# Will this change to a Trainium2 kernel pass its check?

The kernel runs 4 model parts in a row (deberta, vae, musicgen, opt350) on the 8 cores of one Trainium2 chip. It is written with Tile and Bass and kept as a source tree under src/, which a build step joins into one file. The check builds it, runs it in the instruction-level simulator with the race detector on, and compares the outputs with a reference. The source before the change passes.

## The change

~~~diff
--- a/src/deberta/finish.py
+++ b/src/deberta/finish.py
@@ -2,10 +2,10 @@
 from src.common.norm import affine, layer_norm
 from src.common.pe import turn
 from src.deberta import config as c
-def run(kit, work):
+def run(kit):
     nc, par = kit.nc, kit.d_params
     v, vb = kit.kept["d_sum"], kit.kept["d_sumb"]
-    layer_norm(kit, v[:], vb[:], c.EPS, "d_rstd", (0, 1), work)
+    layer_norm(kit, v[:], vb[:], c.EPS, "d_rstd", (0, 1))
     y0T = kit.sb("y0T", [c.KT, c.OWN])
     affine(kit, [y0T], v, par, "g_m", "b_m")
 def by_rows(kit):
--- a/src/deberta/merge.py
+++ b/src/deberta/merge.py
@@ -2,6 +2,7 @@
 from src.common.norm import affine, layer_norm
 from src.common.pe import chain
 from src.deberta import config as c
+from src.musicgen.loads import biases
 def run(kit):
     nc, par = kit.nc, kit.d_params
     send, recv = kit.sb("d_send", [8, c.OWN]), kit.sb("d_recv", [8, c.OWN])
@@ -15,7 +16,7 @@
             kit.stream.hold(last)
         nc.vector.scalar_tensor_tensor(out=v[:, m, :], in0=acc[:], scalar=par.col("b_o", m), in1=own[:, m, :], op0=ALU.add, op1=ALU.add)
         nc.scalar.copy(vb[:, m, :], v[:, m, :])
-    layer_norm(kit, v[:], vb[:], c.EPS, "d_rstd", (4, 5))
+    layer_norm(kit, v[:], vb[:], c.EPS, "d_rstd", (4, 5), biases)
     x1, x1f = kit.sb("d_x1", [c.KT, c.OWN]), kit.sb("d_x1f", [c.KT, c.OWN], F32)
     affine(kit, [x1, x1f], v, par, "g_a", "b_a")
 
--- a/src/musicgen/loads.py
+++ b/src/musicgen/loads.py
@@ -53,5 +53,5 @@
     for w, gain in (("q", "g_a"), ("k", "g_a"), ("v", "g_a"), ("cq", "g_c"), ("up", "g_m")):
         for k in range(c.KT):
             tile = kit.kept[f"m_w{w}"][:, k, :]
-            kit.nc.gpsimd.tensor_scalar(out=tile, in0=tile, scalar1=kit.m_params.col(gain, k), scalar2=None, op0=ALU.mult)
+            kit.nc.vector.tensor_scalar(out=tile, in0=tile, scalar1=kit.m_params.col(gain, k), scalar2=None, op0=ALU.mult)
 
--- a/src/musicgen/plan.py
+++ b/src/musicgen/plan.py
@@ -4,21 +4,21 @@
 PLAN = [
     span("m_rows", 256, "d_tokens", "m_self"),
     span("m_cols", 4 * 48, "d_tokens", "v_attend"),
-    span("m_mask", 512, "d_feed", "m_self"),
-    *(span(f"m_w{n}", HEADS, "d_feed", "m_self") for n in "qkv"),
+    span("m_mask", 512, "d_attend", "m_self"),
+    *(span(f"m_w{n}", HEADS, "d_attend", "m_self") for n in "qkv"),
     span("m_wo", c.KT * ALL, "v_conv1", "m_cross"),
-    span("m_wcq", HEADS, "d_feed", "m_cross"),
-    span("m_wck", 2 * c.MT * 128, "d_feed", "m_self"),
-    span("m_wcv", 2 * c.MT * 128, "d_feed", "m_self"),
-    span("m_mem", 2 * c.MEM, "d_feed", "m_self"),
+    span("m_wcq", HEADS, "d_attend", "m_cross"),
+    span("m_wck", 2 * c.MT * 128, "d_attend", "m_self"),
+    span("m_wcv", 2 * c.MT * 128, "d_attend", "m_self"),
+    span("m_mem", 2 * c.MEM, "d_attend", "m_self"),
     span("m_memT", 2 * c.MEM, "m_self", "m_self"),
     span("m_ckT", 256, "m_self", "m_cross"),
     span("m_cv", 256, "m_self", "m_cross"),
     span("m_wco", c.KT * ALL, "v_conv2", "m_feed"),
-    span("m_wup", 2 * c.KT * c.HID, "d_feed", "m_feed"),
+    span("m_wup", 2 * c.KT * c.HID, "d_attend", "m_feed"),
     span("m_wdn", 2 * 32 * 128, "v_attend", "o_merge"),
-    span("m_b16", 64, "d_finish", "v_conv1"),
-    span("m_bias", 32, "d_finish", "m_feed"),
+    span("m_b16", 64, "d_merge", "d_feed"),
+    span("m_bias", 32, "d_merge", "m_feed"),
     span("m_x", 2 * ALL, "m_self", "o_merge"),
     span("m_xb", ALL, "m_cross", "m_feed"),
     span("m_c", ALL, "m_self", "m_feed"),
--- a/src/schedule.py
+++ b/src/schedule.py
@@ -38,8 +38,7 @@
     for params in (kit.v_params, kit.m_params, kit.o_params):
         params.turn(7)
 def by_hand(kit):
-    d_finish.run(kit, m_loads.biases)
-    m_loads.gains(kit)
+    d_finish.run(kit)
     v_conv.first(kit, v_fold.wait_1, v_fold.normed_1, v_fold.conv_1)
     m_loads.second(kit)
     v_conv.second(kit, v_fold.wait_2, v_fold.normed_2, v_fold.conv_2)
@@ -74,8 +73,8 @@
         kit.tables.ln_exp()
         kit.consts = consts.Consts(kit)
         for step in (
-            d_loads.early, d_tokens.run, d_loads.columns, d_loads.late, late_consts, v_loads.params, m_loads.params, o_loads.params,
-            d_project.run, d_attend.run, d_merge.run, v_loads.weights, m_loads.first, d_feed.run, turn_params,
+            d_loads.early, d_tokens.run, d_loads.columns, d_loads.late, m_loads.first, late_consts, v_loads.params, m_loads.params,
+            o_loads.params, d_project.run, d_attend.run, turn_params, d_merge.run, v_loads.weights, d_feed.run, m_loads.gains,
         ):
             step(kit)
         engine = mybir.EngineType
~~~

## Review

The change moves MusicGen loads, gains and biases earlier and shifts their spans. This read asks how src/schedule.py orders the steps before the change, and which steps stand around m_loads.first, gains and turn_params.

~~~text
$ cat -n src/schedule.py | sed -n '1,80p'
1	from contextlib import ExitStack
2	from concourse import mybir
3	from src.common import consts
4	from src.common.arena import Arena
5	from src.common.exchange import Exchange
6	from src.common.kit import Kit
7	from src.common.stream import Stream
8	from src.common.tables import Tables
9	from src.deberta import attend as d_attend
10	from src.deberta import feed as d_feed
11	from src.deberta import finish as d_finish
12	from src.deberta import loads as d_loads
13	from src.deberta import merge as d_merge
14	from src.deberta import plan as d_plan
15	from src.deberta import project as d_project
16	from src.deberta import tokens as d_tokens
17	from src.musicgen import attend as m_attend
18	from src.musicgen import feed as m_feed
19	from src.musicgen import finish as m_finish
20	from src.musicgen import loads as m_loads
21	from src.musicgen import plan as m_plan
22	from src.opt350 import attend as o_attend
23	from src.opt350 import feed as o_feed
24	from src.opt350 import finish as o_finish
25	from src.opt350 import loads as o_loads
26	from src.opt350 import merge as o_merge
27	from src.opt350 import plan as o_plan
28	from src.vae import attend as v_attend
29	from src.vae import conv as v_conv
30	from src.vae import finish as v_finish
31	from src.vae import fold as v_fold
32	from src.vae import loads as v_loads
33	from src.vae import mix as v_mix
34	from src.vae import plan as v_plan
35	def late_consts(kit):
36	    kit.consts.later(kit)
37	def turn_params(kit):
38	    for params in (kit.v_params, kit.m_params, kit.o_params):
39	        params.turn(7)
40	def by_hand(kit):
41	    d_finish.run(kit, m_loads.biases)
42	    m_loads.gains(kit)
43	    v_conv.first(kit, v_fold.wait_1, v_fold.normed_1, v_fold.conv_1)
44	    m_loads.second(kit)
45	    v_conv.second(kit, v_fold.wait_2, v_fold.normed_2, v_fold.conv_2)
46	    m_loads.third(kit)
47	    v_mix.run(kit, v_fold.wait_3, d_finish.by_rows)
48	    d_finish.send(kit)
49	    o_loads.first(kit)
50	    m_loads.fourth(kit)
51	    v_attend.run(kit)
52	    mixes = m_attend.self_attention(kit, own_output, m_loads.source, o_loads.zero_blocks)
53	    mixes = m_attend.cross_attention(kit, mixes, first_cache)
54	    o_loads.second(kit)
55	    m_feed.run(kit, mixes, second_cache)
56	    m_finish.hand_over(kit)
57	    o_attend.run(kit)
58	    o_merge.run(kit, m_feed.rest, m_finish.output)
59	    o_feed.run(kit)
60	    o_finish.run(kit)
61	def own_output(kit):
62	    v_attend.own(kit)
63	    v_finish.run(kit)
64	def first_cache(kit):
65	    o_loads.turn_cache(kit, 0, 12)
66	def second_cache(kit):
67	    o_loads.turn_cache(kit, 12, 24)
68	def run(tc, ins, outs):
69	    with ExitStack() as stack:
70	        kit = Kit(tc, ins, outs)
71	        kit.arena = Arena(tc, stack, consts.PLAN + d_plan.PLAN + v_plan.PLAN + m_plan.PLAN + o_plan.PLAN)
72	        kit.stream, kit.exchange = Stream(kit), Exchange(kit)
73	        kit.tables = Tables(kit)
74	        kit.tables.ln_exp()
75	        kit.consts = consts.Consts(kit)
76	        for step in (
77	            d_loads.early, d_tokens.run, d_loads.columns, d_loads.late, late_consts, v_loads.params, m_loads.params, o_loads.params,
78	            d_project.run, d_attend.run, d_merge.run, v_loads.weights, m_loads.first, d_feed.run, turn_params,
79	        ):
80	            step(kit)
~~~

Before the change d_attend, d_merge, v_loads.weights, m_loads.first, d_feed and turn_params run in that order, and finish runs in by_hand. This read asks what m_loads.first, biases and gains load, and into which tiles.

~~~text
$ cat -n src/musicgen/loads.py | sed -n '1,60p'
1	from src.common.kit import ALU, BF16, F32, P
2	from src.common.params import Params
3	from src.common.pe import chain, turn
4	from src.musicgen import config as c
5	def params(kit):
6	    rows = [(n, [(0, kit.ins[f"musicgen_{n}"])], 8) for n in ("g_a", "b_a", "g_c", "b_c", "g_m", "b_m")]
7	    kit.m_params = Params(kit, "m", rows, kit.nc.gpsimd)
8	def matrix(kit, tile, name, kt, n):
9	    w = kit.sb(tile, [kt, n])
10	    kit.stream.load(w, (w[:], kit.ins[name].rearrange("(k p) n -> p k n", p=P)))
11	def first(kit):
12	    mem = kit.sb("m_mem", [c.MEM])
13	    kit.stream.load(mem, (mem[:], kit.ins["musicgen_mem"][:, :]))
14	    for n in ("ck", "cv"):
15	        matrix(kit, f"m_w{n}", f"musicgen_w_{n}", c.MT, 128)
16	    for n in ("q", "k", "v", "cq"):
17	        matrix(kit, f"m_w{n}", f"musicgen_w_{n}", c.KT, 128)
18	    matrix(kit, "m_wup", "musicgen_w_up", c.KT, c.HID)
19	    mask = kit.sb("m_mask", [P], F32)
20	    kit.nc.gpsimd.memset(mask[:], 0.0)
21	    kit.nc.gpsimd.affine_select(out=mask[:], in_=mask[:], pattern=[[-1, P]], compare_op=ALU.is_ge, fill=c.MASKED, base=0, channel_multiplier=1)
22	def second(kit):
23	    matrix(kit, "m_wo", "musicgen_w_o", c.KT, c.D)
24	def third(kit):
25	    matrix(kit, "m_wco", "musicgen_w_co", c.KT, c.D)
26	def fourth(kit):
27	    matrix(kit, "m_wdn", "musicgen_w_down", 32, 128)
28	def source(kit):
29	    nc = kit.nc
30	    mem, memT = kit.kept["m_mem"], kit.sb("m_memT", [c.MT, P])
31	    acc = kit.arena.bank(6, [c.MT, P], BF16, "memT")
32	    for k in range(c.MT):
33	        turn(kit, acc[:, k, :], mem[:, k * P : k * P + P])
34	    nc.scalar.copy(memT[:], acc[:])
35	    keys, values = kit.sb("m_ckT", [P]), kit.sb("m_cv", [P])
36	    acc = kit.arena.bank(7, [2, P], F32, "src")
37	    chain(nc, acc[:, 0, :], [(kit.kept["m_wck"][:, k, :], memT[:, k, :]) for k in range(c.MT)])
38	    chain(nc, acc[:, 1, :], [(memT[:, k, :], kit.kept["m_wcv"][:, k, :]) for k in range(c.MT)])
39	    nc.vector.tensor_copy(keys[:], acc[:, 0, :])
40	    nc.vector.tensor_copy(values[:], acc[:, 1, :])
41	def biases(kit):
42	    nc, par = kit.nc, kit.m_params
43	    b, bias = kit.sb("m_b16", [3, c.KT]), kit.sb("m_bias", [8], F32)
44	    acc = kit.arena.bank(7, [8], F32, "bias")
45	    for i, n in enumerate(("b_a", "b_c", "b_m")):
46	        nc.vector.tensor_copy(b[:, i, :], par.cols_of(n))
47	    for col, (w, at, norm) in enumerate((("q", 0, 0), ("k", 0, 0), ("v", 0, 0), ("cq", 0, 1), *(("up", m * P, 2) for m in range(4)))):
48	        chain(nc, acc[:, col : col + 1], [(kit.kept[f"m_w{w}"][:, k, at : at + P], b[:, norm, k : k + 1]) for k in range(c.KT)])
49	    nc.vector.tensor_copy(bias[:], acc[:])
50	    for col in (0, 3):
51	        nc.vector.tensor_scalar(out=bias[:, col : col + 1], in0=bias[:, col : col + 1], scalar1=0.125, scalar2=None, op0=ALU.mult)
52	def gains(kit):
53	    for w, gain in (("q", "g_a"), ("k", "g_a"), ("v", "g_a"), ("cq", "g_c"), ("up", "g_m")):
54	        for k in range(c.KT):
55	            tile = kit.kept[f"m_w{w}"][:, k, :]
56	            kit.nc.gpsimd.tensor_scalar(out=tile, in0=tile, scalar1=kit.m_params.col(gain, k), scalar2=None, op0=ALU.mult)
~~~

The spans are handed to Arena in line 71 of src/schedule.py. This read asks how Arena places a span.

~~~text
$ cat -n src/common/arena.py | sed -n '1,80p'
1	from concourse import mybir
2	from src.common.kit import P
3	SBUF_BYTES = 207 * 1024
4	BANK = 2048
5	ALIGN = 64
6	def place(entries, capacity=SBUF_BYTES):
7	    offsets, done = {}, []
8	    for name, size, first, last in sorted(entries, key=lambda e: (-e[1] * (e[3] - e[2] + 1), e[0])):
9	        size = -(-size // ALIGN) * ALIGN
10	        at = 0
11	        for o, s in sorted((o, s) for o, s, f, l in done if f <= last and first <= l):
12	            if at + size <= o:
13	                break
14	            at = max(at, o + s)
15	        if at + size > capacity:
16	            raise ValueError(f"arena: {name} ({size} bytes, stages {first} to {last}) ends at {at + size}")
17	        offsets[name] = at
18	        done.append((at, size, first, last))
19	    return offsets
20	class Arena:
21	    def __init__(self, tc, stack, entries):
22	        self.sizes = {e[0]: e[1] for e in entries}
23	        assert len(self.sizes) == len(entries), "arena: a name is planned twice"
24	        self.offsets = place(entries)
25	        self.pool = stack.enter_context(tc.sbuf_pool(name="arena", bufs=1))
26	        self.banks = stack.enter_context(tc.psum_pool(name="banks", bufs=1))
27	        self.serial = 0
28	    def sbuf(self, name, shape, dtype):
29	        base = name if name in self.offsets else name.split("#")[0]
30	        self.serial += 1
31	        return self.at(f"{name}_{self.serial}", shape, dtype, self.offsets[base], self.sizes[base])
32	    def ring(self, name, slot, shape, dtype):
33	        size = mybir.dt.size(dtype) * _count(shape)
34	        size = -(-size // 32) * 32
35	        slots = self.sizes[name] // size
36	        self.serial += 1
37	        return self.at(f"{name}_{self.serial}", shape, dtype, self.offsets[name] + slot % slots * size, size)
38	    def at(self, name, shape, dtype, offset, size):
39	        assert mybir.dt.size(dtype) * _count(shape) <= size, (name, shape, size)
40	        return self.pool.tile([P, *shape], dtype, name=name.replace("#", "_"), offset=offset)
41	    def bank(self, bank, shape, dtype, name="acc"):
42	        self.serial += 1
43	        return self.banks.tile([P, *shape], dtype, name=f"{name}_{self.serial}", offset=bank * BANK)
44	def _count(shape):
45	    n = 1
46	    for x in shape:
47	        n *= x
48	    return n
~~~

The lines gave the MusicGen loads, and Arena places spans greedily with first and last stage. This grep asks where src/common defines spans, stages and the span helper.

~~~text
$ grep -rnE 'span\(|STAGES|^    "|^[A-Z_]+ = ' src/common
src/common/stages.py:1:ORDER = (
src/common/stages.py:2:    "start", "d_tokens", "d_project", "d_attend", "d_merge", "d_feed", "d_finish",
src/common/stages.py:3:    "v_conv1", "v_conv2", "v_mix", "v_attend",
src/common/stages.py:4:    "m_self", "m_cross", "m_feed", "o_attend", "o_merge", "o_feed", "o_finish", "end",
src/common/stages.py:6:INDEX = {name: i for i, name in enumerate(ORDER)}
src/common/stages.py:7:def span(name, size, first, last):
src/common/kit.py:3:ACT = mybir.ActivationFunctionType
src/common/kit.py:4:ALU = mybir.AluOpType
src/common/kit.py:5:P = 128
src/common/kit.py:6:CORES = 8
src/common/kit.py:7:GROUPS = [list(range(CORES))]
src/common/arena.py:3:SBUF_BYTES = 207 * 1024
src/common/arena.py:4:BANK = 2048
src/common/arena.py:5:ALIGN = 64
src/common/stream.py:3:RING = 24
src/common/tables.py:2:LN_EXP = "natural_log_exp_and_others"
src/common/consts.py:5:PLAN = [
src/common/consts.py:6:    span("ident", 256, "start", "end"),
src/common/consts.py:7:    span("flip", 256, "start", "d_attend"),
src/common/consts.py:8:    span("ones", 256, "start", "end"),
src/common/consts.py:9:    span("groups", 32, "start", "v_mix"),
src/common/consts.py:10:    span("groupsT", 512, "start", "v_mix"),
src/common/consts.py:11:    span("place", 4 * COLUMNS, "start", "end"),
src/common/consts.py:12:    span("neghalf", 32, "start", "end"),
src/common/exchange.py:4:FLIGHT_NS = {None: 2500, "rest": 8000}
src/common/exchange.py:5:NODE = 128
src/common/exchange.py:6:STORERS = (mybir.EngineType.Pool, mybir.EngineType.SP)
~~~

Arena.place shares bytes between spans with disjoint stages. This read asks which DeBERTa spans are planned and until which stage.

~~~text
$ cat -n src/deberta/plan.py | sed -n '1,80p'
1	from src.common.stages import span
2	from src.deberta import config as c
3	PLAN = [
4	    span("d_rows", 256, "start", "d_finish"),
5	    span("d_cols", 4 * 66, "start", "d_finish"),
6	    *(span(f"d_x#{i}", 4 * c.D, "start", "d_tokens") for i in range(c.PAIRS)),
7	    span("d_xT", 2 * c.KT * c.WIDE, "d_tokens", "d_project"),
8	    *(span(f"d_w{n}", 2 * c.KT * 128, "start", "d_project") for n in "kqv"),
9	    span("d_bqk", 32, "start", "d_project"),
10	    span("d_pick", 256, "start", "d_project"),
11	    span("d_own", 2 * c.KT * c.OWN, "d_project", "d_finish"),
12	    span("d_qT", 2 * c.T, "d_project", "d_project"),
13	    span("d_qA", 2 * c.T, "d_tokens", "d_attend"),
14	    span("d_qB", 2 * 640, "d_tokens", "d_attend"),
15	    span("d_kT", 2 * c.T, "d_project", "d_attend"),
16	    span("d_v", 2 * c.T, "d_project", "d_attend"),
17	    span("d_skewA", 2 * c.SKEW_A, "start", "d_attend"),
18	    span("d_skewB", 2 * c.SKEW_B, "start", "d_attend"),
19	    span("d_skewB0", 2 * c.T, "start", "d_attend"),
20	    span("d_s", 2 * 4 * c.T, "d_attend", "d_attend"),
21	    span("d_p", 2 * 2 * c.T, "d_attend", "d_attend"),
22	    span("d_pT", 2 * 2 * c.T, "d_attend", "d_attend"),
23	    span("d_top", 192, "d_attend", "d_attend"),
24	    span("d_mix", 2 * 15 * 64, "d_attend", "d_attend"),
25	    span("d_mixB", 2 * 4 * c.OWN, "d_tokens", "d_attend"),
26	    span("d_send", 2 * 8 * c.OWN, "d_tokens", "d_merge"),
27	    span("d_recv", 2 * 8 * c.OWN, "start", "d_merge"),
28	    span("d_wo", 2 * 8 * c.D, "start", "d_merge"),
29	    *(span(f"d_wup#{i}", 2 * c.KT * 512, "start", "d_feed") for i in range(c.BLOCKS)),
30	    *(span(f"d_wdn#{i}", 2 * 4 * c.D, "start", "d_feed") for i in range(c.BLOCKS)),
31	    span("d_sum", 4 * c.KT * c.OWN, "d_merge", "d_finish"),
32	    span("d_sumb", 2 * c.KT * c.OWN, "d_merge", "d_finish"),
33	    span("d_rstd", 4 * c.OWN, "d_merge", "d_finish"),
34	    span("d_x1", 2 * c.KT * c.OWN, "d_merge", "d_feed"),
35	    span("d_x1f", 4 * c.KT * c.OWN, "d_merge", "d_feed"),
36	    span("d_hid", 2 * c.HT * c.OWN, "d_feed", "d_feed"),
37	    span("y0T", 2 * c.KT * c.OWN, "d_finish", "v_conv2"),
38	    span("y0rows", 2 * 2 * c.D, "v_conv1", "v_attend"),
39	    span("y0in", 2 * 7 * c.D, "v_mix", "v_attend"),
40	    span("y0in_head", 2 * 7 * c.D, "v_mix", "v_attend"),
41	]
~~~

Arena.place also takes the OPT spans. This read asks which OPT spans are planned and from which stage.

~~~text
$ cat -n src/opt350/plan.py | sed -n '1,60p'
1	from src.common.stages import span
2	from src.opt350 import config as c
3	HEADS = 2 * c.KT * 128
4	PLAN = [
5	    span("o_rows", 256, "d_tokens", "o_finish"),
6	    span("o_cols", 4 * 48, "d_tokens", "o_finish"),
7	    span("o_wq", HEADS, "v_attend", "o_attend"),
8	    span("o_wk", HEADS, "v_attend", "o_attend"),
9	    span("o_wv", HEADS, "v_attend", "o_attend"),
10	    span("o_kraw", 2 * c.B * 128, "v_attend", "m_cross"),
11	    span("o_kT", 2 * c.B * 129, "m_self", "o_attend"),
12	    span("o_vpast", 2 * c.B * 128, "v_attend", "o_attend"),
13	    span("o_wo", 2 * c.KT * c.D, "v_attend", "o_merge"),
14	    span("o_wup", 2 * c.KT * c.HID, "m_cross", "o_feed"),
15	    span("o_wdn", 2 * 32 * 128, "m_cross", "o_feed"),
16	    span("o_qb", 2 * c.B * c.PAIRS, "m_self", "o_attend"),
17	    span("o_dup", 2 * c.KT * c.PAIRS, "o_attend", "o_attend"),
18	    span("o_vnew", 256, "o_attend", "o_attend"),
19	    span("o_p", 2 * 160, "o_attend", "o_attend"),
20	    span("o_small", 32, "o_attend", "o_attend"),
21	    span("o_pT", 128, "o_attend", "o_attend"),
22	    span("o_diag", 128, "o_attend", "o_attend"),
23	    span("o_mix", 64, "o_attend", "o_merge"),
24	    span("o_all", 2 * 8 * c.B, "m_feed", "o_merge"),
25	    span("o_v", 4 * 8 * c.B, "m_feed", "o_finish"),
26	    span("o_vb", 2 * 8 * c.B, "o_merge", "o_finish"),
27	    span("o_x1", 2 * 8 * c.B, "o_merge", "o_feed"),
28	    span("o_x1f", 4 * 8 * c.B, "o_merge", "o_feed"),
29	    span("o_hid", 2 * 4 * c.B, "o_feed", "o_feed"),
30	    span("o_hidall", 2 * 32 * c.B, "m_feed", "o_feed"),
31	    span("o_own", 4 * c.B, "o_feed", "o_feed"),
32	    span("y3T", 2 * 8 * c.B, "o_finish", "o_finish"),
33	    span("y3rows", 2 * c.D, "o_finish", "o_finish"),
34	    span("o_rstd", 4 * c.B, "o_merge", "o_finish"),
35	]
~~~

The params objects are turned earlier after the change. This read asks what turn does, and what cols_of and col read.

~~~text
$ cat -n src/common/params.py | sed -n '1,70p'
1	from src.common.kit import BF16, F32, P
2	class Params:
3	    def __init__(self, kit, layer, rows, queue):
4	        self.kit, self.layer, self.at, self.total = kit, layer, {}, sum(n for _, _, n in rows)
5	        assert self.total <= P
6	        self.stack, at = kit.sb(f"{layer}_rows", [P]), 0
7	        for name, parts, n in rows:
8	            for col, src in parts:
9	                width = src.shape[-1] if n == 1 else P
10	                queue.dma_start(out=self.stack[at : at + n, col : col + width], in_=src.rearrange("(r c) -> r c", c=width))
11	            self.at[name] = (at, n)
12	            at += n
13	    def turn(self, bank):
14	        nc, n = self.kit.nc, self.total
15	        flat = self.kit.arena.bank(bank, [P], BF16, "params")
16	        nc.tensor.transpose(flat[:, :n], self.stack[:n, :], self.kit.consts.ident[:n, :n])
17	        self.cols = self.kit.sb(f"{self.layer}_cols", [n], F32)
18	        nc.vector.tensor_copy(self.cols[:], flat[:, :n])
19	    def col(self, name, i=0, rows=slice(0, P)):
20	        at, n = self.at[name]
21	        assert i < n
22	        return self.cols[rows, at + i : at + i + 1]
23	    def cols_of(self, name):
24	        at, n = self.at[name]
25	        return self.cols[:, at : at + n]
~~~

Hazards to decide: tiles of m_loads.first start at d_attend in the plan but are requested before d_project.run, so they may sit on d_project bytes; first-fit may overflow 211968 bytes; bank 7 may be shared. This grep asks for every size constant in the plans.

~~~text
$ grep -rnE '^[A-Z_, ]+ = ' src
src/opt350/config.py:1:B, D, KT, S, HID, PAIRS = 24, 1024, 8, 128, 512, 64
src/opt350/config.py:2:EPS = 1e-5
src/opt350/plan.py:3:HEADS = 2 * c.KT * 128
src/opt350/plan.py:4:PLAN = [
src/opt350/attend.py:5:HEADS = (slice(0, 64), slice(64, 128))
src/deberta/config.py:1:T, D, KT, HID, HT, E = 1280, 768, 6, 3072, 24, 64
src/deberta/config.py:2:TILES, PAIRS = T // 128, T // 256
src/deberta/config.py:3:BLOCKS = HID // 512
src/deberta/config.py:4:HEAD = 256
src/deberta/config.py:5:OWN_HEAD, EDGE = 32, 2
src/deberta/config.py:6:OWN = OWN_HEAD + EDGE + 128 + EDGE
src/deberta/config.py:7:MAIN = slice(OWN_HEAD + EDGE, OWN - EDGE)
src/deberta/config.py:8:WIDE = T + EDGE
src/deberta/config.py:9:EPS = 1e-5
src/deberta/config.py:10:SKEW_A = T + 9 * 128
src/deberta/config.py:11:SKEW_B = T + 3 * 128
src/deberta/project.py:5:A, B = slice(0, 64), slice(64, 128)
src/deberta/project.py:6:CHUNKS = ((0, 512), (512, 512), (1024, 256))
src/deberta/plan.py:3:PLAN = [
src/deberta/attend.py:4:BIG = 3.0e38
src/deberta/attend.py:5:PARTS = (((0, 512), (512, 512), (1024, 256)), ((256, 512), (768, 512), (0, 256)))
src/deberta/attend.py:6:A, B = slice(0, 64), slice(64, 128)
src/deberta/attend.py:7:ON_DVE = (0, 2, 4, 6)
src/musicgen/config.py:1:T, D, KT, MEM, MT, HID = 128, 1024, 8, 768, 6, 512
src/musicgen/config.py:2:EPS = 1e-5
src/musicgen/config.py:3:MASKED = -(2.0 ** 100)
src/musicgen/config.py:4:LAST, REST = slice(104, 128), slice(0, 104)
src/musicgen/plan.py:3:HEADS, ALL = 2 * c.KT * 128, 2 * c.D
src/musicgen/plan.py:4:PLAN = [
src/musicgen/attend.py:5:HEADS = (slice(0, 64), slice(64, 128))
src/vae/config.py:1:N, C, CT, TAPS = 1024, 512, 4, 3
src/vae/config.py:2:EPS = 1e-6
src/vae/config.py:3:SCALE = 0.044194174
src/vae/config.py:4:SHARE = 16 * 8
src/vae/config.py:5:GROUPS = 8
src/vae/config.py:6:ODD = slice(1, 256, 2)
src/vae/config.py:7:FIRST = slice(34, 162)
src/vae/config.py:8:WIDE = slice(32, 164)
src/vae/plan.py:3:W = 2 * c.CT * c.C
src/vae/plan.py:4:PLAN = [
(69 lines in all)
~~~

MusicGen tiles would be requested before d_project.run. This read asks which tiles d_project.run still reads or requests, and which instructions use them.

~~~text
$ cat -n src/deberta/project.py | sed -n '1,60p'
1	from concourse import bass
2	from src.common.kit import ACT, ALU, F32, P, ds
3	from src.common.pe import Evac, chain
4	from src.deberta import config as c
5	A, B = slice(0, 64), slice(64, 128)
6	CHUNKS = ((0, 512), (512, 512), (1024, 256))
7	def run(kit):
8	    nc, bank = kit.nc, kit.arena.bank
9	    xT, kT, qT = kit.kept["d_xT"], kit.sb("d_kT", [c.T]), kit.sb("d_qT", [c.T])
10	    qA, bias = kit.kept["d_qA"], kit.kept["d_bqk"]
11	    for i, (at, n) in enumerate(CHUNKS):
12	        acc = bank(4 + i, [512], F32, "k")
13	        chain(nc, acc[:, :n], [(kit.kept["d_wk"][:, k, :], xT[:, k, at : at + n]) for k in range(c.KT)])
14	        nc.scalar.activation(out=kT[:, at : at + n], in_=acc[:, :n], func=ACT.Identity, bias=bias[:, 1:2])
15	    for i, (at, n) in enumerate(CHUNKS):
16	        acc = bank((7, 4, 5)[i], [512], F32, "q")
17	        chain(nc, acc[:, :n], [(kit.kept["d_wq"][:, k, :], xT[:, k, at : at + n]) for k in range(c.KT)])
18	        tiles = lambda t, rows: t[rows, at : at + n].rearrange("p (t i) -> p t i", i=P)
19	        nc.vector.tensor_scalar(out=tiles(qA, A), in0=backwards(acc[A, :n]), scalar1=bias[A, 0:1], scalar2=0.125, op0=ALU.add, op1=ALU.mult)
20	        nc.scalar.activation(out=tiles(qT, B), in_=backwards(acc[B, :n]), func=ACT.Identity, bias=bias[B, 2:3], scale=0.125)
21	    values(kit, xT)
22	    pick_half(kit, qT)
23	    own = kit.sb("d_own", [c.KT, c.OWN])
24	    nc.vector.tensor_copy(own[:, :, : c.OWN_HEAD], xT[:, :, ds(kit.pid.load("dve") * 32, 32)])
25	    nc.vector.tensor_copy(own[:, :, c.OWN_HEAD :], xT[:, :, ds(kit.pid.load("dve") * 128 + c.HEAD - c.EDGE, 128 + 2 * c.EDGE)])
26	def values(kit, xT):
27	    v, evac = kit.sb("d_v", [c.TILES, P]), Evac(kit, "av")
28	    bias = (kit.kept["d_pick"][:2, :], kit.kept["d_rows"][:2, :])
29	    for i in range(0, c.TILES, 4):
30	        n = min(4, c.TILES - i)
31	        acc = kit.arena.bank((6, 7, 4)[i // 4], [4, P], F32, "v")
32	        for j in range(n):
33	            chain(kit.nc, acc[:, j, :], [(xT[:, k, (i + j) * P : (i + j + 1) * P], kit.kept["d_wv"][:, k, :]) for k in range(c.KT)] + [bias])
34	        evac.copy(v[:, i : i + n, :], acc[:, :n, :])
35	def backwards(ap):
36	    (part, (step, n)) = ap.ap
37	    return bass.AP(ap.tensor, ap.offset + (P - 1) * step, [part, [P * step, n // P], [-step, P]])
38	def pick_half(kit, qT):
39	    nc, qB, rows = kit.nc, kit.kept["d_qB"], B
40	    f0, f1 = kit.consts.flag(0, rows), kit.consts.flag(1, rows)
41	    for out, a, b in ((qB[rows, 0:128], 0, 128), (qB[rows, 128:640], 256, 768)):
42	        n = out.shape[-1]
43	        nc.vector.tensor_scalar(out=out, in0=qT[rows, a : a + n], scalar1=f0, scalar2=None, op0=ALU.mult)
44	        nc.vector.scalar_tensor_tensor(out=out, in0=qT[rows, b : b + n], scalar=f1, in1=out, op0=ALU.mult, op1=ALU.add)
~~~

First-fit puts new m_wup (stages 3 to 13) at 49152 to 57344, and d_wk (0 to 2, 1536 bytes) fits at 54912, behind d_x#1. The two share bytes while d_project.run still reads d_wk. This grep asks where the libraries treat tiles that overlap by offset.

~~~text
$ grep -rnE 'overlap|offset=' docs
(library or docs, not printed)
~~~

The grep in docs pointed to docs/trainium-docs/programming-models/02-tile.md, lines 48 to 65, on tiles placed by offset. This read asks what happens if an older tile is used after a newer one on its bytes is written.

~~~text
$ cat -n docs/trainium-docs/programming-models/02-tile.md | sed -n '44,72p'
(library or docs, not printed)
~~~

02-tile.md lines 48 to 58 showed that a tile's first write waits for the last use of tiles written earlier on its bytes. So d_qT, stage 2 alone, matters more than d_wk: its gap at stage 2 starts at 48768, where d_recv ends. This grep asks who uses d_qT and m_wup.

~~~text
$ grep -rnE 'm_wup|d_qT|qT\b|m_w\{|"up"' src
src/opt350/feed.py:8:    acc = kit.arena.bank(1, [4, 32], F32, "up")
src/deberta/feed.py:9:        acc = kit.arena.bank(m % 4, [c.OWN], F32, "up")
src/deberta/project.py:9:    xT, kT, qT = kit.kept["d_xT"], kit.sb("d_kT", [c.T]), kit.sb("d_qT", [c.T])
src/deberta/project.py:20:        nc.scalar.activation(out=tiles(qT, B), in_=backwards(acc[B, :n]), func=ACT.Identity, bias=bias[B, 2:3], scale=0.125)
src/deberta/project.py:22:    pick_half(kit, qT)
src/deberta/project.py:38:def pick_half(kit, qT):
src/deberta/project.py:43:        nc.vector.tensor_scalar(out=out, in0=qT[rows, a : a + n], scalar1=f0, scalar2=None, op0=ALU.mult)
src/deberta/project.py:44:        nc.vector.scalar_tensor_tensor(out=out, in0=qT[rows, b : b + n], scalar=f1, in1=out, op0=ALU.mult, op1=ALU.add)
src/deberta/plan.py:12:    span("d_qT", 2 * c.T, "d_project", "d_project"),
src/deberta/attend.py:82:        qT, kT = self.kit.kept[q], self.kit.kept["d_kT"]
src/deberta/attend.py:86:                ins = self.nc.tensor.matmul(self.t["score"][:, cols], lhsT=qT[:, tile * P : tile * P + P],
src/musicgen/feed.py:20:    acc = kit.arena.bank(bank, [4, n], F32, "up")
src/musicgen/feed.py:22:        chain(kit.nc, acc[:, m, :], [(kit.kept["m_wup"][:, k, m * P : m * P + P], cb[:, k, cols]) for k in range(c.KT)])
src/musicgen/plan.py:8:    *(span(f"m_w{n}", HEADS, "d_feed", "m_self") for n in "qkv"),
src/musicgen/plan.py:18:    span("m_wup", 2 * c.KT * c.HID, "d_feed", "m_feed"),
src/musicgen/plan.py:28:    span("m_qT", 256, "m_self", "m_cross"),
src/musicgen/loads.py:15:        matrix(kit, f"m_w{n}", f"musicgen_w_{n}", c.MT, 128)
src/musicgen/loads.py:17:        matrix(kit, f"m_w{n}", f"musicgen_w_{n}", c.KT, 128)
src/musicgen/loads.py:18:    matrix(kit, "m_wup", "musicgen_w_up", c.KT, c.HID)
src/musicgen/loads.py:47:    for col, (w, at, norm) in enumerate((("q", 0, 0), ("k", 0, 0), ("v", 0, 0), ("cq", 0, 1), *(("up", m * P, 2) for m in range(4)))):
src/musicgen/loads.py:48:        chain(nc, acc[:, col : col + 1], [(kit.kept[f"m_w{w}"][:, k, at : at + P], b[:, norm, k : k + 1]) for k in range(c.KT)])
src/musicgen/loads.py:53:    for w, gain in (("q", "g_a"), ("k", "g_a"), ("v", "g_a"), ("cq", "g_c"), ("up", "g_m")):
src/musicgen/loads.py:55:            tile = kit.kept[f"m_w{w}"][:, k, :]
src/musicgen/attend.py:24:def heads(kit, qT, kT, v, mask, bias, *meanwhile):
src/musicgen/attend.py:30:        nc.tensor.matmul(score[i][:], lhsT=qT[rows, :], rhs=kT[rows, :], start=True, stop=True)
src/musicgen/attend.py:71:    qT, kT, v, column = kit.sb("m_qT", [P]), kit.sb("m_kT", [P]), kit.sb("m_v", [P]), kit.sb("m_rcol", [1], F32)
src/musicgen/attend.py:79:    finished(kit, qT, q, rstd, bias[:, 0:1], 0.125)
src/musicgen/attend.py:84:    return heads(kit, qT, kT, v, kit.kept["m_mask"], bias[:, 2:3], *meanwhile)
src/musicgen/attend.py:87:    qT, acc = kit.sb("m_qT", [P]), product(kit, "m_wcq", cb, 0)
src/musicgen/attend.py:89:    finished(kit, qT, acc, rstd, kit.kept["m_bias"][:, 3:4], 0.125)
src/musicgen/attend.py:90:    return heads(kit, qT, kit.kept["m_ckT"], kit.kept["m_cv"], None, None, *meanwhile)
src/vae/fold.py:5:PARTS = {"v_wqk": ("v_wqT", "v_wkT"), "v_wvo": ("v_wvT", "v_wo")}
src/vae/fold.py:29:    for i, (w, col) in enumerate((("v_wkT", 0), ("v_wqT", 1), ("v_wo", 2))):
~~~

The grep and the listing of src/musicgen/loads.py showed m_wup read in its line 48, scaled in its line 56 and read last in src/musicgen/feed.py line 22; d_qT is first written in src/deberta/project.py line 20. Question for the check: does the build stop on d_qT and m_wup waiting for each other?

## Verdict

1. m_loads.first now stands before d_project.run, but its new spans start at d_attend, so arena.py line 11 lets them share bytes with spans ending at d_project.
2. First-fit: m_wco 0 to 16384, m_wo to 32768, o_wo to 49152, m_wup 49152 to 57344. At stage d_project, d_wo, d_wdn#0 to #2, d_xT and d_recv fill up to 48768 and d_wk starts at 54912. d_qT (2560 bytes, d_project alone) fits at 48768 to 51328, on bytes of m_wup.
3. Before, m_wup was requested after d_project.run. Now m_wup is written first in program order. By 02-tile.md line 48, d_qT's first write (project.py line 20) waits for m_wup's last use (musicgen/feed.py line 22), which likely depends on d_project, d_attend and later steps. That is a cycle.
4. d_wk at 54912 is written before m_wup; m_wup's load waits for its last read. That wait alone orders the bytes, but it also sits behind d_project.
5. Gains on the vector engine follow the bias chains in program order on the same tiles; Tile likely orders them. turn_params precedes merge, so cols exist. Bank 7 users and the full fit in 211968 bytes stay open and weigh less.

Forecast: deadlock.

## The check

~~~text
tile_stack_deberta_vae_musicgen_opt350.py: 46 modules, 1609 lines
E   concourse.bass_interp.DeadlockException: Deadlock detected!
E   Tile m_wv_57_383 (needed by I-4243, InstRemoteWaitInc from src/common/stream.py:14) is waiting for a slot of tag 'offset=129024 bytes=2048 bufs=1 align_bytes=32' of pool 'arena' (bufs=1); live tiles on the bytes of that tag's free slots: d_wv_15_152.
E   Tile v_w1_115_1380 (needed by I-4286, InstRemoteWaitInc from src/common/stream.py:14) is waiting for a slot of tag 'offset=0 bytes=12288 bufs=1 align_bytes=32' of pool 'arena' (bufs=1); all of that tag's slots are held by d_wo_39_290.
E   Tile o_kraw_223_2617 (needed by I-4341, InstRemoteWaitInc from src/common/stream.py:14) is waiting for a slot of tag 'offset=105472 bytes=6144 bufs=1 align_bytes=32' of pool 'arena' (bufs=1); live tiles on the bytes of that tag's free slots: d_wup_3_43_313, d_wup_4_44_318.
E   Tile v_wo_120_1409 (needed by I-4311, InstRemoteWaitInc from src/common/stream.py:14) is waiting for a slot of tag 'offset=131072 bytes=4096 bufs=1 align_bytes=32' of pool 'arena' (bufs=1); live tiles on the bytes of that tag's free slots: d_send_23_193, d_skewB0_16_158.
E   Tile m_wup_59_393 (needed by I-4253, InstRemoteWaitInc from src/common/stream.py:14) is waiting for a slot of tag 'offset=49152 bytes=8192 bufs=1 align_bytes=32' of pool 'arena' (bufs=1); live tiles on the bytes of that tag's free slots: d_bqk_37_284, d_pick_38_285.
E   Tile v_wq_117_1394 (needed by I-4296, InstRemoteWaitInc from src/common/stream.py:14) is waiting for a slot of tag 'offset=135168 bytes=4096 bufs=1 align_bytes=32' of pool 'arena' (bufs=1); live tiles on the bytes of that tag's free slots: d_kT_64_443, d_qA_21_191, d_skewB0_16_158.
E   Tile v_74_527 (needed by I-528, InstMatmult from src/common/pe.py:4) is waiting for a slot of tag 'offset=14336 bytes=2048 bufs=1 align_bytes=32' of pool 'banks' (bufs=1); all of that tag's slots are held by q_69_469.
E   Tile v_75_557 (needed by I-558, InstMatmult from src/common/pe.py:4) is waiting for a slot of tag 'offset=8192 bytes=2048 bufs=1 align_bytes=32' of pool 'banks' (bufs=1); all of that tag's slots are held by q_70_478.
E   Tile d_p_83_588 (needed by I-4272, InstRemoteWaitInc from src/common/pipeline.py:30) is waiting for a slot of tag 'offset=40960 bytes=2560 bufs=1 align_bytes=32' of pool 'arena' (bufs=1); live tiles on the bytes of that tag's free slots: d_xT_20_190.
E   Tile pT_78_583 (needed by I-4267, InstRemoteWaitInc from src/common/pipeline.py:30) is waiting for a slot of tag 'offset=10240 bytes=2048 bufs=1 align_bytes=32' of pool 'banks' (bufs=1); all of that tag's slots are held by q_71_487.
E   Tile d_p_84_589 (needed by I-4273, InstRemoteWaitInc from src/common/pipeline.py:30) is waiting for a slot of tag 'offset=43520 bytes=2560 bufs=1 align_bytes=32' of pool 'arena' (bufs=1); live tiles on the bytes of that tag's free slots: d_xT_20_190.
E   Tile d_s_81_586 (needed by I-4270, InstRemoteWaitInc from src/common/pipeline.py:30) is waiting for a slot of tag 'offset=30720 bytes=5120 bufs=1 align_bytes=32' of pool 'arena' (bufs=1); live tiles on the bytes of that tag's free slots: d_xT_20_190.
E   Tile d_s_82_587 (needed by I-4271, InstRemoteWaitInc from src/common/pipeline.py:30) is waiting for a slot of tag 'offset=35840 bytes=5120 bufs=1 align_bytes=32' of pool 'arena' (bufs=1); live tiles on the bytes of that tag's free slots: d_xT_20_190.
E   Tile v_wv_119_1404 (needed by I-4306, InstRemoteWaitInc from src/common/stream.py:14) is waiting for a slot of tag 'offset=139264 bytes=4096 bufs=1 align_bytes=32' of pool 'arena' (bufs=1); live tiles on the bytes of that tag's free slots: d_kT_64_443, d_pT_85_590.
E   If the tiles on a line above must be live at the same time, raise bufs= for their tag or give some of them another tag.
E   If tiles on the same bytes must be live at the same time, give one of them other bytes, for example with offset= or a larger ring window.
Core 0 deadlocked waiting for tile slot m_wv_57_383 (space=SB, bytes=262144, tag=Some("offset=129024 bytes=2048 bufs=1 align_bytes=32_arena_95")) in I-4243
Core 0 deadlocked waiting for tile slot v_w1_115_1380 (space=SB, bytes=1572864, tag=Some("offset=0 bytes=12288 bufs=1 align_bytes=32_arena_95")) in I-4286
Core 0 deadlocked waiting for tile slot o_kraw_223_2617 (space=SB, bytes=786432, tag=Some("offset=105472 bytes=6144 bufs=1 align_bytes=32_arena_95")) in I-4341
Core 0 deadlocked waiting for tile slot v_wo_120_1409 (space=SB, bytes=524288, tag=Some("offset=131072 bytes=4096 bufs=1 align_bytes=32_arena_95")) in I-4311
Core 0 deadlocked waiting for tile slot m_wup_59_393 (space=SB, bytes=1048576, tag=Some("offset=49152 bytes=8192 bufs=1 align_bytes=32_arena_95")) in I-4253
Core 0 deadlocked waiting for tile slot v_wq_117_1394 (space=SB, bytes=524288, tag=Some("offset=135168 bytes=4096 bufs=1 align_bytes=32_arena_95")) in I-4296
Core 0 deadlocked waiting for tile slot v_74_527 (space=PSUM, bytes=262144, tag=Some("offset=14336 bytes=2048 bufs=1 align_bytes=32_banks_98")) in I-528
Core 0 deadlocked waiting for tile slot v_75_557 (space=PSUM, bytes=262144, tag=Some("offset=8192 bytes=2048 bufs=1 align_bytes=32_banks_98")) in I-558
Core 0 deadlocked waiting for tile slot d_p_83_588 (space=SB, bytes=327680, tag=Some("offset=40960 bytes=2560 bufs=1 align_bytes=32_arena_95")) in I-4272
Core 0 deadlocked waiting for tile slot pT_78_583 (space=PSUM, bytes=262144, tag=Some("offset=10240 bytes=2048 bufs=1 align_bytes=32_banks_98")) in I-4267
Core 0 deadlocked waiting for tile slot d_p_84_589 (space=SB, bytes=327680, tag=Some("offset=43520 bytes=2560 bufs=1 align_bytes=32_arena_95")) in I-4273
Core 0 deadlocked waiting for tile slot d_s_81_586 (space=SB, bytes=655360, tag=Some("offset=30720 bytes=5120 bufs=1 align_bytes=32_arena_95")) in I-4270
Core 0 deadlocked waiting for tile slot d_s_82_587 (space=SB, bytes=655360, tag=Some("offset=35840 bytes=5120 bufs=1 align_bytes=32_arena_95")) in I-4271
Core 0 deadlocked waiting for tile slot v_wv_119_1404 (space=SB, bytes=524288, tag=Some("offset=139264 bytes=4096 bufs=1 align_bytes=32_arena_95")) in I-4306
(cores stuck: [0]; every core's waits and its program are in check.log)
1 failed
~~~

## Finding the cause

The check confirmed a deadlock at the build: m_wup and m_wv wait for slots on bytes of d_bqk, d_pick and d_wv, and the banks of q_69 to q_71 stay held. The printed list does not name d_qT. This grep asks what check.log says of d_qT.

~~~text
$ grep -rnE d_qT check.log
(nothing)
~~~

This grep asks which instructions check.log ties to m_wup and to project.py lines 19 and 20.

~~~text
$ grep -rnE 'm_wup|project.py:(19|20)|I-4253' check.log
19:Core 0, ins I-4254, InstNoOp from src/common/stream.py:14 deadlocked waiting for instruction I-4253, InstRemoteWaitInc from src/common/stream.py:14 to start in instruction I-4254
21:Core 0, ins I-395, BassTileCriticalSection from src/common/stream.py:14 deadlocked waiting for instruction I-4253, InstRemoteWaitInc from src/common/stream.py:14 to start in instruction I-395
23:Core 0, ins I-397, InstRemoteWaitInc from src/common/stream.py:14 deadlocked waiting for instruction I-4253, InstRemoteWaitInc from src/common/stream.py:14 to complete in instruction I-397
28:Core 0, ins I-477, InstActivation from src/deberta/project.py:20 deadlocked waiting for instruction I-4253, InstRemoteWaitInc from src/common/stream.py:14 to start in instruction I-477
29:Core 0, ins I-486, InstActivation from src/deberta/project.py:20 deadlocked waiting for instruction I-4253, InstRemoteWaitInc from src/common/stream.py:14 to start in instruction I-486
30:Core 0, ins I-495, InstActivation from src/deberta/project.py:20 deadlocked waiting for instruction I-4253, InstRemoteWaitInc from src/common/stream.py:14 to start in instruction I-495
122:Core 0, ins I-573, InstTensorScalarPtr from src/deberta/project.py:43 deadlocked waiting for instruction I-477, InstActivation from src/deberta/project.py:20 to complete in instruction I-573
123:Core 0, ins I-574, InstTensorScalarPtr from src/deberta/project.py:44 deadlocked waiting for instruction I-477, InstActivation from src/deberta/project.py:20 to complete in instruction I-574
125:Core 0, ins I-575, InstTensorScalarPtr from src/deberta/project.py:43 deadlocked waiting for instruction I-486, InstActivation from src/deberta/project.py:20 to complete in instruction I-575
126:Core 0, ins I-575, InstTensorScalarPtr from src/deberta/project.py:43 deadlocked waiting for instruction I-477, InstActivation from src/deberta/project.py:20 to complete in instruction I-575
127:Core 0, ins I-576, InstTensorScalarPtr from src/deberta/project.py:44 deadlocked waiting for instruction I-495, InstActivation from src/deberta/project.py:20 to complete in instruction I-576
128:Core 0, ins I-576, InstTensorScalarPtr from src/deberta/project.py:44 deadlocked waiting for instruction I-486, InstActivation from src/deberta/project.py:20 to complete in instruction I-576
136:Core 0, ins I-4276, InstRemoteWaitInc from src/common/pipeline.py:30 deadlocked waiting for instruction I-477, InstActivation from src/deberta/project.py:20 to start in instruction I-4276
1094:Core 0, ins I-4301, InstRemoteWaitInc from src/common/stream.py:14 deadlocked waiting for instruction I-477, InstActivation from src/deberta/project.py:20 to start in instruction I-4301
10063:Core 0, ins I-4096, BassTilePoolBoundary (release boundary of pool banks) from src/schedule.py:68 deadlocked waiting for instruction I-495, InstActivation from src/deberta/project.py:20 to complete in instruction I-4096
[cut]
~~~

biases now runs in merge and takes bank 7. This grep asks which steps request which bank in src/deberta.

~~~text
$ grep -rnE 'bank\(' src/deberta
src/deberta/tokens.py:9:        acc = kit.arena.bank(i % 4, [c.KT, P], BF16, "xT")
src/deberta/feed.py:9:        acc = kit.arena.bank(m % 4, [c.OWN], F32, "up")
src/deberta/feed.py:15:        acc = kit.arena.bank(4 + m % 4, [c.OWN], F32, "down")
src/deberta/project.py:12:        acc = bank(4 + i, [512], F32, "k")
src/deberta/project.py:16:        acc = bank((7, 4, 5)[i], [512], F32, "q")
src/deberta/project.py:31:        acc = kit.arena.bank((6, 7, 4)[i // 4], [4, P], F32, "v")
src/deberta/merge.py:13:        acc = kit.arena.bank(m % 4, [c.OWN], F32, "o")
src/deberta/finish.py:14:        n, acc = cols.stop - cols.start, kit.arena.bank(5 + i, [c.KT, P], BF16, "y0")
src/deberta/attend.py:16:        score=bank(0, [2 * c.T], F32, "score"), turned=[bank(5, [5, P], BF16, "pT"), bank(6, [5, P], BF16, "pT")], acc=bank(7, [4, P], F32, "mix"),
src/deberta/attend.py:26:        acc = kit.arena.bank(bank, [len(jobs_), P], BF16, "mixT")
~~~

A cure may place m_loads.first between d_project.run and d_attend.run. This read asks which tiles and banks d_attend takes.

~~~text
$ cat -n src/deberta/attend.py | sed -n '1,80p'
1	from src.common.kit import ACT, ALU, BF16, F32, P
2	from src.common.pipeline import ACTE, DVE, PE, Pipeline
3	from src.deberta import config as c
4	BIG = 3.0e38
5	PARTS = (((0, 512), (512, 512), (1024, 256)), ((256, 512), (768, 512), (0, 256)))
6	A, B = slice(0, 64), slice(64, 128)
7	ON_DVE = (0, 2, 4, 6)
8	def jobs():
9	    a = lambda i: (A, "d_qA", i, "d_skewA", 1152 - 128 * i)
10	    b = lambda k: (B, "d_qB", k, "d_skewB" if k else "d_skewB0", 384 - 128 * (k - 1) if k else 0)
11	    return [b(0), b(1), b(2)], [b(3), b(4)], [a(0), a(1), a(2), a(3)], [a(4), a(5), a(6), a(7)], [a(8), a(9)]
12	def run(kit):
13	    nc, bank, kept = kit.nc, kit.arena.bank, kit.kept
14	    send, mixB = kit.kept["d_send"], kit.kept["d_mixB"]
15	    t = dict(
16	        score=bank(0, [2 * c.T], F32, "score"), turned=[bank(5, [5, P], BF16, "pT"), bank(6, [5, P], BF16, "pT")], acc=bank(7, [4, P], F32, "mix"),
17	        s=[kit.arena.ring("d_s", i, [c.T], F32) for i in (0, 1)], p=[kit.arena.ring("d_p", i, [c.T], BF16) for i in (0, 1)],
18	        pT=[kit.arena.ring("d_pT", i, [c.TILES, P], BF16) for i in (0, 1)], top=kit.sb("d_top", [3, 16], F32), mix=kit.sb("d_mix", [15, 64]),
19	    )
20	    Attention(kit, t).emit()
21	    targets(kit, t["mix"])
22	    halves(kit, send, mixB)
23	def targets(kit, mix):
24	    nc, send, mixB = kit.nc, kit.kept["d_send"], kit.kept["d_mixB"]
25	    for n, (rows, dst, jobs_, bank) in enumerate(((B, mixB, range(0, 5), 0), (A, send, range(5, 11), 1), (A, send, range(11, 15), 3))):
26	        acc = kit.arena.bank(bank, [len(jobs_), P], BF16, "mixT")
27	        for j, i in enumerate(jobs_):
28	            nc.tensor.transpose(acc[rows, j, :], mix[:, i, :], kit.consts.flip[:])
29	        heads = (1, 2, 0)[n]
30	        copy = nc.scalar.copy if n == 1 else nc.vector.tensor_copy
31	        for k in range(heads):
32	            copy(dst[rows, 4 * k : 4 * k + 4, : c.OWN_HEAD], acc[rows, k, :].rearrange("p (s i) -> p s i", s=4))
33	        at = 4 if n == 2 else 0
34	        copy(dst[rows, at : at + 4, c.MAIN], acc[rows, heads:, :])
35	def halves(kit, send, mixB):
36	    nc = kit.nc
37	    for half in (0, 1):
38	        nc.vector.tensor_scalar(out=send[B, 4 * half : 4 * half + 4, :], in0=mixB[B, :, :], scalar1=kit.consts.flag(half, B), scalar2=None, op0=ALU.mult)
39	    low, high, end = c.OWN_HEAD, c.OWN - c.EDGE, c.OWN
40	    nc.vector.tensor_copy(send[:, 1:8, low : low + c.EDGE], send[:, 0:7, high - c.EDGE : high])
41	    nc.vector.tensor_copy(send[:, 0:7, high:end], send[:, 1:8, low + c.EDGE : low + 2 * c.EDGE])
42	class Attention:
43	    def __init__(self, kit, tiles):
44	        self.kit, self.nc, self.t, self.line = kit, kit.nc, tiles, Pipeline(kit, "attend")
45	        self.jobs, self.groups = [], []
46	        for g, members in enumerate(jobs()):
47	            self.groups.append((len(self.jobs), len(members)))
48	            self.jobs += [(g, slot, *m) for slot, m in enumerate(members)]
49	        n = len(self.jobs)
50	        self.main, self.shared, self.max, self.exp, self.value, self.out = ([None] * n for _ in range(6))
51	        self.turn, self.empty = [[None, None] for _ in range(n)], [[None, None] for _ in range(n)]
52	    def emit(self):
53	        n = len(self.jobs)
54	        self.scores(0)
55	        self.scores_shared(0)
56	        for i in range(n + 3):
57	            if i < n:
58	                self.maximum(i)
59	            if 0 <= i - 3:
60	                self.group_end(i - 3)
61	            if i + 1 < n:
62	                self.scores(i + 1)
63	            if 0 <= i - 1 < n:
64	                self.turns(i - 1)
65	            if i + 1 < n:
66	                self.scores_shared(i + 1)
67	            if i < n:
68	                self.exponent(i)
69	            if 0 <= i - 1 < n:
70	                self.empties(i - 1)
71	            if 0 <= i - 2 < n:
72	                self.values(i - 2)
73	        flat = [x for v in self.t.values() for x in (v if isinstance(v, list) else [v])]
74	        kept = [self.kit.kept[k] for k in ("d_qA", "d_qB", "d_kT", "d_v", "d_skewA", "d_skewB", "d_skewB0")]
75	        self.line.run([*flat, *kept, self.kit.consts.ident])
76	    def columns(self, i, part):
77	        first, count = PARTS[i % 2][part]
78	        base = i % 2 * c.T
79	        return first, slice(base + first, base + first + count), count
80	    def score(self, i, parts, *after):
~~~

check.log lines 28 to 30 show the writes of project.py line 20 waiting for I-4253, the start of m_wup's load; by the check's message, I-4253 waits for d_bqk, which that same line reads. Question for the run: does the build find an order once m_loads.first stands between d_project.run and d_attend.run?

The message names m_wup, asked for by I-4253 at offset 49152 and blocked by live d_bqk and d_pick. In check.log lines 28 to 30 the three activations of src/deberta/project.py line 20 wait for I-4253 to start: they write d_qT, which first-fit puts on bytes of m_wup (48768 to 51328 against 49152 to 57344), and m_wup comes first in program order. The same activations read d_bqk, so d_bqk stays live, m_wup cannot start, and d_qT cannot be written. The other slots listed (m_wv on d_wv, banks of q, then the VAE loads) likely queue behind this cycle. The change set it off in src/schedule.py by placing m_loads.first before d_project.run, while its spans in src/musicgen/plan.py begin at d_attend, after d_project.

~~~diff
--- a/src/schedule.py
+++ b/src/schedule.py
@@ -73,8 +73,8 @@
         kit.tables.ln_exp()
         kit.consts = consts.Consts(kit)
         for step in (
-            d_loads.early, d_tokens.run, d_loads.columns, d_loads.late, m_loads.first, late_consts, v_loads.params, m_loads.params,
-            o_loads.params, d_project.run, d_attend.run, turn_params, d_merge.run, v_loads.weights, d_feed.run, m_loads.gains,
+            d_loads.early, d_tokens.run, d_loads.columns, d_loads.late, late_consts, v_loads.params, m_loads.params,
+            o_loads.params, d_project.run, m_loads.first, d_attend.run, turn_params, d_merge.run, v_loads.weights, d_feed.run, m_loads.gains,
         ):
             step(kit)
         engine = mybir.EngineType
~~~

The build likely finds an order, since d_qT, d_bqk, d_pick and d_wv are written and last used before the MusicGen tiles in program order, and the spans from d_attend on do not overlap them in time. The run on 8 cores then likely passes with the outputs matching the reference.

~~~text
tile_stack_deberta_vae_musicgen_opt350.py: 46 modules, 1609 lines
Relative error of output 0 in the simulator: 2.747e-03
Relative error of output 1 in the simulator: 3.805e-03
Relative error of output 2 in the simulator: 5.024e-03
Relative error of output 3 in the simulator: 9.510e-03
1 passed
~~~

## Why

The change put m_loads.first before d_project.run in src/schedule.py, while m_wup's span starts at d_attend, so by first-fit d_qT, planned for d_project alone, shares bytes with m_wup. By 02-tile.md, the first write of a tile placed with offset= waits for the last use of tiles written earlier on its bytes. At the build, m_wup's slot was blocked by live d_bqk and d_pick, and the activations of src/deberta/project.py line 20, which read d_bqk and write d_qT, waited for m_wup's I-4253 to start. Moving only m_loads.first to just after d_project.run made the check pass; the runs do not isolate d_qT from other shared bytes. The order failed with m_loads.first ahead of d_project.run and its spans starting after d_project, and held in both versions where it followed d_project.run.

Read before the verdict: src/schedule.py:1-80, src/musicgen/loads.py:1-60, src/common/arena.py:1-80, src/deberta/plan.py:1-80, src/opt350/plan.py:1-60, src/common/params.py:1-70, src/deberta/project.py:1-60, docs/trainium-docs/programming-models/02-tile.md:44-72.
